# Will this change to a Trainium2 kernel pass its check?

The kernel runs 3 model parts in a row (electra, cnx2, lstm) on the 8 cores of one Trainium2 chip. It is written with Tile and Bass and kept as a source tree under src/, which a build step joins into one file. The check builds it, runs it in the instruction-level simulator with the race detector on, and compares the outputs with a reference. The source before the change passes.

## The change

~~~diff
--- a/src/common/weave.py
+++ b/src/common/weave.py
@@ -31,8 +31,8 @@
             while quanta and name in self.stages:
                 self.step(name)
                 quanta -= 1
-    def race(self):
+    def race(self, quanta):
         while self.stages:
             for name in reversed([*self.stages]):
-                self.step(name)
+                self.window(name, quanta)
 
--- a/src/lstm/chain.py
+++ b/src/lstm/chain.py
@@ -31,10 +31,11 @@
                     side.add(names[c], tail.tail(env, c, projection.ps))
         side.share(EMITS, 3 if i < 4 else 1)
         warm(env, 1 if any(n in side.stages for n in names) else 6)
-        side.share(names, 2)
+        for name in names:
+            side.window(name, 2)
     warm(env, 6)
     projection.step(STEPS - 1)
     side.finish(*EMITS)
     side.add(names[-1], tail.tail(env, len(CHUNKS) - 1, projection.ps))
-    side.race()
+    side.race(2)
 
--- a/src/lstm/tail.py
+++ b/src/lstm/tail.py
@@ -2,6 +2,7 @@
 from src.common.norms import inverse_root
 from src.common.transposes import flip
 from src.common.vectors import column
+from src.common.weave import AWAY
 from src.lstm.config import BANKS, CHUNKS, EPS, HT, KT, OWN, SEQ, slot
 from src.lstm.plan import HID
 def tiles(env, i):
@@ -27,7 +28,7 @@
     nc.vector.tensor_tensor(t("z")[:], ps[:], t("res")[:], ALU.add)
     nc.vector.bn_stats(t("stats")[:], t("z")[:])
     env.exchange.gather(t("all_stats")[:], t("stats")[:], "R p c -> S p R c")
-    yield
+    yield AWAY
     small, zn, znT, out = t("small"), t("zn"), t("znT"), t("hin")
     nc.vector.bn_aggr(small[:, 0:2], t("all_stats")[:].rearrange("p r c -> p (r c)"))
     inverse_root(env, small[:, 2:3], small[:, 1:2], EPS)
@@ -38,7 +39,7 @@
     flip(env, znT[0:64, 1:2, :], [t("znb")[:, 128:192]], BANKS["flip"], nc.vector.tensor_copy)
     pairs = [(out[:, 0:8, :], znT[:, 0, :]), (out[:, 8:12, :], znT[0:64, 1, :])]
     env.exchange.send(pairs, out[:], repeat="R (b u) n -> S (R u) b n", sizes={"u": 16})
-    yield
+    yield AWAY
     for m in range(HT):
         ups = env.arena.turn(BANKS["up"], [128, n], name="lup")
         for kt in range(KT):
~~~

## Review

The diff changes race in src/common/weave.py, replaces share by per-name window calls in src/lstm/chain.py, and yields AWAY in src/lstm/tail.py. This look asks what step, window, share and AWAY do in src/common/weave.py, and so how the stage order changes.

~~~text
$ cat -n src/common/weave.py | sed -n '1,60p'
1	DONE, AWAY = object(), object()
2	def run_all(stage):
3	    for _ in stage:
4	        pass
5	class Side:
6	    def __init__(self):
7	        self.stages = {}
8	    def add(self, name, stage):
9	        assert name not in self.stages, name
10	        self.stages[name] = stage
11	    def step(self, name):
12	        got = next(self.stages[name], DONE)
13	        if got is DONE:
14	            del self.stages[name]
15	        return got
16	    def go(self, name, quanta=1):
17	        for _ in range(quanta):
18	            if name not in self.stages:
19	                return
20	            self.step(name)
21	    def window(self, name, quanta):
22	        for _ in range(quanta):
23	            if name not in self.stages or self.step(name) in (AWAY, DONE):
24	                return
25	    def finish(self, *names):
26	        for name in names:
27	            while name in self.stages:
28	                self.step(name)
29	    def share(self, names, quanta):
30	        for name in names:
31	            while quanta and name in self.stages:
32	                self.step(name)
33	                quanta -= 1
34	    def race(self):
35	        while self.stages:
36	            for name in reversed([*self.stages]):
37	                self.step(name)
~~~

The printed lines show that share spends one budget of quanta over the names in order, finishing one first, while window gives each name its own quanta and stops at AWAY or DONE; race stepped each once, in reverse. This look, following the diff's second hunk, asks how src/lstm/tail.py allocates its tiles and PSUM banks, and where it yields.

~~~text
$ cat -n src/lstm/tail.py | sed -n '1,70p'
1	from src.common.env import ACT, ALU
2	from src.common.norms import inverse_root
3	from src.common.transposes import flip
4	from src.common.vectors import column
5	from src.lstm.config import BANKS, CHUNKS, EPS, HT, KT, OWN, SEQ, slot
6	from src.lstm.plan import HID
7	def tiles(env, i):
8	    return lambda name: env.tile(f"l_{name}_{i}")
9	def bias_row(env, ps, n, bias):
10	    env.nc.tensor.matmul(ps, lhsT=env.tile("ones")[0:1, :n], rhs=bias, start=True, stop=False)
11	class Projection:
12	    def __init__(self, env):
13	        self.env, self.ps = env, None
14	    def step(self, i):
15	        env, nc = self.env, self.env.nc
16	        first, steps = next(c for c in CHUNKS if c[0] <= i < sum(c))
17	        if i == first:
18	            self.ps = env.arena.turn(BANKS["proj"], [steps * SEQ, OWN], name="proj")
19	        out = self.ps[(i - first) * SEQ : (i - first + 1) * SEQ, :]
20	        bias_row(env, out, SEQ, env.tile("l_bo")[:])
21	        for kt in range(KT):
22	            q, b = slot(kt)
23	            nc.tensor.matmul(out, lhsT=env.tile("l_trail")[:, i + 1, q, b, :], rhs=env.tile("l_wo")[:, kt, :], start=False, stop=kt == KT - 1)
24	def tail(env, i, ps):
25	    nc, t, (first, steps) = env.nc, tiles(env, i), CHUNKS[i]
26	    n, rows = steps * SEQ, slice(first * SEQ, (first + steps) * SEQ)
27	    nc.vector.tensor_tensor(t("z")[:], ps[:], t("res")[:], ALU.add)
28	    nc.vector.bn_stats(t("stats")[:], t("z")[:])
29	    env.exchange.gather(t("all_stats")[:], t("stats")[:], "R p c -> S p R c")
30	    yield
31	    small, zn, znT, out = t("small"), t("zn"), t("znT"), t("hin")
32	    nc.vector.bn_aggr(small[:, 0:2], t("all_stats")[:].rearrange("p r c -> p (r c)"))
33	    inverse_root(env, small[:, 2:3], small[:, 1:2], EPS)
34	    nc.vector.tensor_scalar(zn[:], t("z")[:], small[:, 0:1], small[:, 2:3], op0=ALU.subtract, op1=ALU.mult)
35	    nc.vector.tensor_tensor(zn[:], zn[:], env.tile("l_g")[:n, :], ALU.mult)
36	    nc.vector.tensor_tensor(t("znb")[:], zn[:], env.tile("l_b")[:n, :], ALU.add)
37	    flip(env, znT[:, 0:1, :], [t("znb")[:, 0:128]], BANKS["flip"], nc.vector.tensor_copy)
38	    flip(env, znT[0:64, 1:2, :], [t("znb")[:, 128:192]], BANKS["flip"], nc.vector.tensor_copy)
39	    pairs = [(out[:, 0:8, :], znT[:, 0, :]), (out[:, 8:12, :], znT[0:64, 1, :])]
40	    env.exchange.send(pairs, out[:], repeat="R (b u) n -> S (R u) b n", sizes={"u": 16})
41	    yield
42	    for m in range(HT):
43	        ups = env.arena.turn(BANKS["up"], [128, n], name="lup")
44	        for kt in range(KT):
45	            nc.tensor.matmul(ups[:], lhsT=env.tile("l_up")[:, kt, m * 128 : (m + 1) * 128], rhs=out[:, kt, :], start=kt == 0, stop=kt == KT - 1)
46	        nc.scalar.activation(t("hid")[:, m, :], ups[:], ACT.Relu, bias=column(env, "l_hid", HID, "lstm_b_mup")[:, m : m + 1])
47	        if n > 32:
48	            env.exchange.gather(t("hall")[:, :, m, :], t("hid")[:, m, :], "R p n -> S p R n")
49	            yield
50	    if n == 32:
51	        env.exchange.gather(t("hall")[:], t("hid")[:], "R p m n -> S p R m n")
52	        yield
53	    ys = env.arena.turn(BANKS["down"], [n, OWN], name="ldown")
54	    bias_row(env, ys[:], n, env.tile("l_bdown")[:])
55	    for m in range(HT):
56	        for r in range(8):
57	            nc.tensor.matmul(ys[:], lhsT=t("hall")[:, r, m, :], rhs=env.tile("l_down")[:, HT * r + m, :], start=False, stop=(m, r) == (HT - 1, 7))
58	        if m < HT - 1:
59	            yield
60	    nc.vector.tensor_tensor(t("y")[:], ys[:], t("z")[:], ALU.add)
61	    every = env.dram["y2"]
62	    env.exchange.collect(every[rows, :], lambda r: every[rows, r * OWN : (r + 1) * OWN], t("y")[:], env.outs[2][rows, :])
~~~

In src/lstm/tail.py the tail takes banks flip, up and down through arena.turn, and it yields at line 59 in the middle of the ldown accumulation, so interleaved tails may both hold ldown. This look, from the BANKS and CHUNKS imports there, asks which bank numbers these names have and how many chunks exist.

~~~text
$ cat -n src/lstm/config.py | sed -n '1,50p'
1	D, GATES, SEQ, STEPS, OWN = 1536, 4, 32, 12, 192
2	GROUPS, WIDE, SLIM = 4, 48, 16
3	KT = 12
4	XK = 6
5	HIDDEN, MINE = 3072, 384
6	HT = MINE // 128
7	EPS = 1e-5
8	SPLIT = ("core_a", "core_b", "hbm")
9	SHARDS = {
10	    "lstm_h0": (None, SPLIT),
11	    "lstm_c0": (None, SPLIT),
12	    "lstm_w_o": (None, SPLIT),
13	    "lstm_b_o": (SPLIT,),
14	    "lstm_g_m": (SPLIT,),
15	    "lstm_b_m": (SPLIT,),
16	    "lstm_w_mup": (None, SPLIT),
17	    "lstm_b_mup": (SPLIT,),
18	    "lstm_w_mdown": (None, SPLIT),
19	    "lstm_b_mdown": (SPLIT,),
20	}
21	CHUNKS = ((0, 4), (4, 4), (8, 3), (11, 1))
22	BANKS = {"prepare": (5, 6), "gates": (0, 1), "proj": (2, 3), "flip": (4,), "up": (5,), "down": (6,)}
23	def slot(kt):
24	    j, t = divmod(kt, 3)
25	    return (2 * j + t, 0) if t < 2 else (2 * j, 1)
~~~

The same tail lines leave open how its stages are interleaved by the second hunk of the diff. This look, from that hunk, asks in src/lstm/chain.py when each tail is added, when names are stepped, and what else runs between.

~~~text
$ cat -n src/lstm/chain.py | sed -n '1,60p'
1	from src.cnx2 import emit
2	from src.common.env import ACT
3	from src.common.warm import warm
4	from src.electra import emit as e_emit
5	from src.electra.config import SECOND
6	from src.lstm import recur, tail
7	from src.lstm.config import CHUNKS, STEPS
8	EMITS = ("cnx2 emit", "electra emit a", "electra emit b")
9	def run(env):
10	    side, projection = env.side, tail.Projection(env)
11	    side.finish("electra b")
12	    env.nc.scalar.preload_act_table(ACT.Sigmoid)
13	    side.finish("lstm prepare")
14	    side.add("cnx2 emit", emit.emit(env))
15	    side.add("electra emit b", e_emit.emit(env, SECOND))
16	    side.add("unpack", emit.unpack(env))
17	    warm(env, 4)
18	    side.go("unpack")
19	    env.stream.advance("l_xin_2")
20	    names = [f"tail {c}" for c in range(len(CHUNKS))]
21	    ps = recur.drive(env, 0)
22	    for i in range(STEPS):
23	        recur.step(env, i, ps)
24	        side.go("unpack", 1)
25	        if i + 1 < STEPS:
26	            ps = recur.drive(env, i + 1)
27	        if i > 0:
28	            projection.step(i - 1)
29	            for c, (first, steps) in enumerate(CHUNKS):
30	                if first + steps == i:
31	                    side.add(names[c], tail.tail(env, c, projection.ps))
32	        side.share(EMITS, 3 if i < 4 else 1)
33	        warm(env, 1 if any(n in side.stages for n in names) else 6)
34	        side.share(names, 2)
35	    warm(env, 6)
36	    projection.step(STEPS - 1)
37	    side.finish(*EMITS)
38	    side.add(names[-1], tail.tail(env, len(CHUNKS) - 1, projection.ps))
39	    side.race()
~~~

BANKS gives down the single bank 6, up 5 and flip 4. Counted by yields, race(2) has tail 3 open ldown in its fourth step and, in the same round, tail 2 open ldown in its sixth, before tail 3 ends. The down hazard turns on turn; this look asks where turn is defined and called.

~~~text
$ grep -rnE 'def turn|\.turn\(' src
src/electra/project.py:15:    ps = env.arena.turn(PROJECT["qk"], [128, part.cols], name="qk")
src/electra/rows.py:31:    ps = env.arena.turn(part.banks["up"], [128, GROUP, n], name="up")
src/electra/attend.py:7:        ps = env.arena.turn(part.banks["scores"], [128, 2, 512], name="scores")
src/electra/attend.py:22:        ps = env.arena.turn(part.banks["keys"], [128, part.cols], name="keys")
src/electra/attend.py:31:        ps = env.arena.turn(part.banks["mix"], [n, 4, 65], name="mix")
src/electra/load.py:29:    vectors.turn(env, "e_chan", PROJECT["vectors"])
src/cnx2/mlp.py:15:    ps = [env.arena.turn(BANKS["up"], [128, 8, OWN], name="up") for _ in range(HT)]
src/cnx2/mlp.py:50:        banks = [env.arena.turn(BANKS["down"], [128, n], name="down") for _ in piece]
src/cnx2/conv.py:9:    u = env.arena.turn(BANKS["piece"], [128, len(piece), OWN], name="conv")
src/cnx2/fold.py:8:    ps = env.arena.turn(BANKS["piece"], [128, len(piece), got.shape[3]], name="fold")
src/cnx2/load.py:24:    vectors.turn(env, "c_chan", BANKS["prepare"])
src/cnx2/load.py:26:    vectors.turn(env, "c_hid", BANKS["prepare"])
src/common/arena.py:50:    def turn(self, banks, shape, dtype=F32, name="turn"):
src/common/transposes.py:5:    ps = env.arena.turn(banks, [width, len(blocks), n + n % 2], BF16, name="flip")
src/common/vectors.py:17:def turn(env, name, banks):
src/common/vectors.py:32:    ps = env.arena.turn(banks, [128, tiles], name="bias")
src/common/norms.py:38:                self.mean = self.env.arena.turn(self.banks, [128, n], name="mean")
src/common/norms.py:47:        v = env.arena.turn(self.banks, [n, 1], name="var")
src/common/norms.py:55:        self.rstd = env.arena.turn(self.banks, [128, n], name="rstd")
src/lstm/recur.py:13:    ps = env.arena.turn(BANKS["gates"], [128, GATES, WIDE], name="gates")
src/lstm/tail.py:18:            self.ps = env.arena.turn(BANKS["proj"], [steps * SEQ, OWN], name="proj")
src/lstm/tail.py:43:        ups = env.arena.turn(BANKS["up"], [128, n], name="lup")
src/lstm/tail.py:53:    ys = env.arena.turn(BANKS["down"], [n, OWN], name="ldown")
src/lstm/load.py:35:    vectors.turn(env, "l_hid", BANKS["prepare"])
~~~

The result showed turn defined at src/common/arena.py:50, and the ldown call at src/lstm/tail.py:53 among its callers. This look asks what turn does with the earlier tile of a bank: whether it frees it at once.

~~~text
$ cat -n src/common/arena.py | sed -n '1,62p'
1	import concourse.bass as bass
2	from src.common.env import BF16, F32
3	SBUF_BYTES = 207 * 1024
4	BANK_BYTES = 2048
5	BANKS = 8
6	SIZE = {BF16: 2, F32: 4}
7	def width(shape, dtype):
8	    n = SIZE[dtype]
9	    for d in shape[1:]:
10	        n *= d
11	    return -(-n // 32) * 32
12	def lay_out(plan, order):
13	    at = {stage: i for i, stage in enumerate(order)}
14	    placed, offsets = [], {}
15	    for name, (shape, dtype, first, last) in sorted(plan.items(), key=lambda kv: (-width(*kv[1][:2]), kv[0])):
16	        a, b, w = at[first], at[last], width(shape, dtype)
17	        assert a <= b, name
18	        busy = sorted((lo, hi) for lo, hi, c, d in placed if not (d < a or b < c))
19	        spot = 0
20	        for lo, hi in busy:
21	            if spot + w <= lo:
22	                break
23	            spot = max(spot, hi)
24	        offsets[name] = spot
25	        placed.append((spot, spot + w, a, b))
26	        assert spot + w <= SBUF_BYTES, f"{name}: SBUF is full at {spot + w}"
27	    return offsets, max(hi for _, hi, _, _ in placed)
28	class Arena:
29	    def __init__(self, tc, stack, plan, order):
30	        self.plan, self.tiles, self.lasting = plan, {}, {}
31	        self.offsets, self.used = lay_out(plan, order)
32	        self.sbuf = stack.enter_context(tc.tile_pool(name="arena", bufs=1))
33	        self.psum = stack.enter_context(tc.tile_pool(name="banks", bufs=1, space=bass.MemoryType.PSUM))
34	        self.turns = {}
35	    def tile(self, name):
36	        if name not in self.tiles:
37	            shape, dtype, _, _ = self.plan[name]
38	            self.tiles[name] = self.sbuf.tile(list(shape), dtype, name=name, tag=name, offset=self.offsets[name])
39	        return self.tiles[name]
40	    def bank(self, at, shape, dtype=F32, name="bank"):
41	        assert at * BANK_BYTES + width(shape, dtype) <= BANKS * BANK_BYTES
42	        return self.psum.tile(list(shape), dtype, name=f"{name}_{at}", tag=f"{name}_{at}_{self.count()}", offset=at * BANK_BYTES)
43	    def fixed(self, key, at, shape, dtype=F32):
44	        if key not in self.lasting:
45	            self.lasting[key] = self.bank(at, shape, dtype, name=key)
46	        return self.lasting[key]
47	    def count(self):
48	        self.turns["n"] = self.turns.get("n", 0) + 1
49	        return self.turns["n"]
50	    def turn(self, banks, shape, dtype=F32, name="turn"):
51	        k = self.turns[banks] = self.turns.get(banks, -1) + 1
52	        return self.bank(banks[k % len(banks)], shape, dtype, name)
~~~

src/common/arena.py:40-52 shows that turn frees nothing: each call makes a freshly tagged PSUM tile at the bank's fixed offset, so two ldown tiles would lie on the same bytes of bank 6. This look asks where the libraries handle tiles of explicit offset that overlap, and what a release waits for.

~~~text
$ grep -rnE 'overlap|explicit offset|offset is not None|[Rr]elease.*(last|tile)|[Dd]eadlock' docs
(library or docs, not printed)
~~~

The grep pointed to docs/trainium-docs/programming-models/02-tile.md, lines 48 and 62, where hand-placed tiles may overlap, a tile's first write waits for the last use of tiles written earlier on its bytes, and some overlaps end the compile. This look asks what happens there when the earlier tile is written again after the later tile's first write.

~~~text
$ cat -n docs/trainium-docs/programming-models/02-tile.md | sed -n '46,66p'
(library or docs, not printed)
~~~

The page showed that the later tile's first write waits for the last use of tiles written earlier there. Emission order decides it, so this look, from Side's methods, asks who else in src/ steps stages, and whether instructions keep written order.

~~~text
$ grep -rnE 'side\.|manual_schedule|TileContext|schedul|tile_critical|Side\(|priority' src
src/main.py:3:from src.schedule import SHARDS, run
src/electra/chain.py:43:    side.add("electra attend b", attend_b(env))
src/electra/chain.py:44:    side.add("cnx2 diagonals 0", c_load.diagonals(env, 0))
src/electra/chain.py:45:    side.add("cnx2 diagonals 1", c_load.diagonals(env, 1))
src/electra/chain.py:47:        side.go("cnx2 diagonals 0", k in (0, 1, 3, 4))
src/electra/chain.py:51:    side.finish("cnx2 diagonals 0")
src/electra/chain.py:52:    side.go("electra attend b")
src/electra/chain.py:55:    side.add("electra b", rest_of_b(env))
src/cnx2/chain.py:17:        env.side.go(name, quanta)
src/cnx2/chain.py:31:    env.side.add("electra emit a", e_emit.emit(env, FIRST))
src/schedule.py:59:    env.exchange, env.stream, env.side = Exchange(env), Stream(env), Side()
src/schedule.py:62:    with tc.manual_schedule():
src/schedule.py:75:        env.side.add("lstm prepare", l_load.prepare(env))
src/common/stream.py:20:        with self.env.tc.tile_critical(name=f"stream_{self.turn}", done=done):
src/common/pipeline.py:49:        with self.env.tc.tile_critical(name=f"{self.name}_{name}", done=done):
src/lstm/chain.py:11:    side.finish("electra b")
src/lstm/chain.py:13:    side.finish("lstm prepare")
src/lstm/chain.py:14:    side.add("cnx2 emit", emit.emit(env))
src/lstm/chain.py:15:    side.add("electra emit b", e_emit.emit(env, SECOND))
src/lstm/chain.py:16:    side.add("unpack", emit.unpack(env))
src/lstm/chain.py:18:    side.go("unpack")
src/lstm/chain.py:24:        side.go("unpack", 1)
src/lstm/chain.py:31:                    side.add(names[c], tail.tail(env, c, projection.ps))
src/lstm/chain.py:32:        side.share(EMITS, 3 if i < 4 else 1)
src/lstm/chain.py:33:        warm(env, 1 if any(n in side.stages for n in names) else 6)
src/lstm/chain.py:34:        side.share(names, 2)
src/lstm/chain.py:37:    side.finish(*EMITS)
src/lstm/chain.py:38:    side.add(names[-1], tail.tail(env, len(CHUNKS) - 1, projection.ps))
src/lstm/chain.py:39:    side.race()
~~~

The grep shows manual_schedule at src/schedule.py:62, and tail names stepped just in src/lstm/chain.py at lines 33 to 39, apart from a variable name at src/cnx2/chain.py:17. This look asks how far manual_schedule reaches and whether the LSTM chain runs inside it.

~~~text
$ cat -n src/schedule.py | sed -n '25,95p'
25	ORDER = ["start", "c_load", "e_project", "e_attend_a", "e_rows_a", *C_STAGES, *L_STAGES, "end"]
26	PLAN = consts.PLAN | E_PLAN | C_PLAN | L_PLAN
27	LATE = {"e_attend_b": "c_up_0", "e_rows_b": "c_emit", "e_emit_a": "l_recur", "e_emit_b": "l_recur", "c_emit_": "l_recur"}
28	def settle(plan):
29	    early = {"e_attend_b": "e_rows_a", "e_rows_b": "e_rows_a", "e_emit_a": "c_conv_0", "e_emit_b": "c_conv_0", "c_emit": "c_fold_1"}
30	    return {name: (shape, dtype, early.get(first, first), LATE.get(last, last)) for name, (shape, dtype, first, last) in plan.items()}
31	def plan_loads(env):
32	    ll = l_load.loads(env)
33	    small, now = e_load.loads(env)
34	    env.stream.vectors(small + c_load.vector_loads(env))
35	    env.stream.vectors_later = {"e_got_a": ll["small"]}
36	    env.stream.load(now)
37	    rest = c_load.loads(env, 0) + c_load.loads(env, 1) + ll["in"] + ll["back"] + ll["out"] + ll["up"] + ll["down"]
38	    sizes = {"e_got_a": 3.6, "c_edges": 1.2, "c_hall_0_2": 0.6, "c_sizes_0": 0.5, "c_got_0_2": 1.3, "c_hall_1_2": 0.8, "c_sizes_1": 0.5}
39	    env.stream.plan({key: (mb * 1e6, LIMIT) for key, mb in sizes.items()} | {"l_xin_2": (0, 300_000)}, rest)
40	def open_first_round(env):
41	    y0 = env.dram["y0"] = env.nc.dram_tensor("y0_rows", [640, 512], BF16)
42	    names = ["e_got_a", "c_edges", "e_got_b", "c_sizes_0", "c_sizes_1"]
43	    names += [f"c_{t}_{b}_{p}" for t in ("hall", "got") for b in range(2) for p in range(len(PIECES))]
44	    env.exchange.open(3 + 2 * (2 * len(PIECES) + 1) + 1, [env.tile(n)[:] for n in names] + [y0[:, :]])
45	def open_second_round(env):
46	    y1 = env.dram["y1"] = env.nc.dram_tensor("y1_rows", [384, 768], BF16)
47	    mine = env.dram["y1_mine"] = env.nc.dram_tensor("y1_mine", [384, 192], BF16)
48	    y2 = env.dram["y2"] = env.nc.dram_tensor("y2_rows", [384, 1536], BF16)
49	    names = ["l_xin_0", "l_xin_1", "l_xin_2", "l_trail", *(f"l_{t}_{i}" for i in range(len(CHUNKS)) for t in ("all_stats", "hin", "hall"))]
50	    env.exchange.open(len(PIECES) + 2 + 1 + STEPS + 1 + sum(4 if steps == 1 else 6 for _, steps in CHUNKS), [env.tile(n)[:] for n in names] + [env.dram["y0"][:, :], y1[:, :], mine[:, :], y2[:, :]], stream="lstm")
51	def next_round(env):
52	    env.exchange.close()
53	    open_second_round(env)
54	    l_recur.share_first(env)
55	def run(env, stack):
56	    nc, tc = env.nc, env.tc
57	    env.arena = Arena(tc, stack, settle(PLAN), ORDER)
58	    print("SBUF bytes per partition:", env.arena.used)
59	    env.exchange, env.stream, env.side = Exchange(env), Stream(env), Side()
60	    env.next_round = lambda: next_round(env)
61	    env.pipes = {name: Pipeline(env, name) for name in ("chain", "side")}
62	    with tc.manual_schedule():
63	        e_load.first(env)
64	        consts.make(env)
65	        warm(env, 11)
66	        env.ranks = {"sync": nc.sync.partition_id(), "vector": nc.vector.partition_id(), "gpsimd": nc.gpsimd.partition_id()}
67	        e_project.set_ones(env)
68	        c_load.edges(env)
69	        c_mlp.clear_edges(env)
70	        l_load.clear_pads(env)
71	        open_first_round(env)
72	        plan_loads(env)
73	        e_chain.run(env)
74	        c_chain.run(env)
75	        env.side.add("lstm prepare", l_load.prepare(env))
76	        l_chain.run(env)
77	        env.exchange.close()
~~~

The grep of docs pointed to line 206 of docs/trainium-docs/programming-models/02-tile.md, about written orders that cannot run, and src/schedule.py:62 opens manual_schedule. This look asks whether that mode keeps the written order on one engine, and what happens to a slot freed by a later instruction of the same engine.

~~~text
$ cat -n docs/trainium-docs/programming-models/02-tile.md | sed -n '196,212p'
(library or docs, not printed)
~~~

src/schedule.py:62-76 runs l_chain under manual_schedule, and the page says of such a region that the compile ends in a deadlock if an instruction is in need of a pool slot which nothing but a later instruction of its own engine gives back. This look, from src/schedule.py:50, asks whether Exchange's definition assigns semaphores by call order and asserts anything the new order could violate.

~~~text
$ grep -rnE 'class Exchange|def (open|close|gather|send|collect|take|next|post)\(|assert|sem.*(alloc|pop|next|\[)|wait_ge|then_inc' src/common
src/common/arena.py:17:        assert a <= b, name
src/common/arena.py:26:        assert spot + w <= SBUF_BYTES, f"{name}: SBUF is full at {spot + w}"
src/common/arena.py:41:        assert at * BANK_BYTES + width(shape, dtype) <= BANKS * BANK_BYTES
src/common/stream.py:23:                    nc.sync.wait_ge(ring[over % RING], 16 * (over // RING + 1))
src/common/stream.py:25:                nc.sync.dma_start(out=out, in_=in_).then_inc(ring[n % RING], 16)
src/common/weave.py:9:        assert name not in self.stages, name
src/common/exchange.py:5:class Exchange:
src/common/exchange.py:9:    def open(self, sems, landings, stream=None):
src/common/exchange.py:12:    def close(self):
src/common/exchange.py:13:        assert self.taken == len(self.round.sems), (self.taken, len(self.round.sems))
src/common/exchange.py:16:    def send(self, pairs, landing, key=None, **pattern):
src/common/exchange.py:17:        sem, total, sent = self.round.sems[self.taken], 0, self.sent.setdefault(key or landing.tensor.name, [])
src/common/exchange.py:22:        self.round.wait_inc(sem, total, acquire=[landing])
src/common/exchange.py:26:    def gather(self, out, in_, pattern, landing=None, **how):
src/common/exchange.py:30:    def collect(self, landing, spot, in_, out):
src/common/exchange.py:31:        nc, sem = self.env.nc, self.round.sems[self.taken]
src/common/exchange.py:35:        assert len(counts) == 1, counts
src/common/exchange.py:42:                self.round.wait_inc(sem, sum(*counts), acquire=[landing])
src/common/pipeline.py:12:                queue.wait_ge(sem, value)
src/common/pipeline.py:16:        inst.then_inc(self.sems[engine], 1)
src/common/pipeline.py:17:        return self.sems[engine], self.counts[engine]
src/common/pipeline.py:41:        return {(self.sems[e], self.counts[e]): [t[:] for t in tiles.values()] for e, tiles in self.touched.items()}
src/common/pipeline.py:45:        self.sems = {engine: env.tc.alloc_semaphore(f"{name}_{engine}") for engine in ("tensor", "scalar", "vector")}
~~~

The last grep showed Exchange taking semaphores by call order (src/common/exchange.py:17, 31) and asserting the total taken at line 13; it showed no other assertion there that the new order plainly breaks. The verdict is to settle whether overlapping ldown tiles on bank 6 stop the build.

## Verdict

1. The change gives each tail two steps per round, cut short at AWAY. Before, race gave each tail one.

2. With HT = 3, a tail of more than 32 columns opens ldown (src/lstm/tail.py:53) in its sixth step and ends in its eighth. Tail 3 (n = 32) opens it in its fourth and ends in its sixth.

3. Before: share left tail 2 unstarted. The reversed race stepped tail 3 first, so its sixth step preceded tail 2's sixth in the same round, and the ldown tiles never met.

4. Now: tail 2 takes its first step at i = 11. In race round 1, tail 3 takes step 1, tail 2 step 2, then tail 1 steps 7-8, its last. Round 2 is tail 3 step 2, tail 2 steps 3-4. Round 3 is tail 3 steps 3-4, opening ldown, then tail 2 steps 5-6, opening ldown too. Tail 3 steps 5-6 follow in round 4.

5. BANKS["down"] is (6,), and arena.py:40-52 puts both tiles at one offset. Tail 2's first write waits for tail 3's last use, which needs matmuls written later on the tensor engine. manual_schedule (src/schedule.py:62) likely keeps that order, so the wait closes a cycle.

6. Up and flip: lup is opened and read before each yield (lines 43-49), and flip is called within one step. Exchange semaphores follow call order. SBUF lifetimes and the wait_inc internals were not read and stay open, weighing less.

Forecast: deadlock.

## The check

~~~text
tile_stack_electra_cnx2_lstm.py: 37 modules, 1365 lines
E   concourse.bass_interp.DeadlockException: Deadlock detected!
E   Tile ldown_6_4526 (needed by I-4527, InstMatmult from src/lstm/tail.py:11) is waiting for a slot of tag 'ldown_6_146' of pool 'banks' (bufs=1); live tiles on the bytes of that tag's free slots: ldown_6_4500.
E   If tiles on the same bytes must be live at the same time, give one of them other bytes, for example with offset= or a larger ring window.
Core 0 deadlocked waiting for tile slot ldown_6_4526 (space=PSUM, bytes=262144, tag=Some("ldown_6_146_banks_98")) in I-4527
(cores stuck: [0]; every core's waits and its program are in check.log)
1 failed
~~~

## Finding the cause

The check refused ldown_6_4526, whose first writer is bias_row at src/lstm/tail.py:11, while ldown_6_4500 lived on bank 6: the predicted overlap. A second bank for down would cure it; this look asks, from arena.py's fixed and bank methods, which source lines hold bank numbers outright.

~~~text
$ grep -rnE 'BANKS|\.fixed\(|\.bank\(|banks\b.*\(|PROJECT = |banks=|\(7|7,\)' src
src/electra/config.py:28:PROJECT = {"flip": (0, 1, 2), "qk": (3, 4), "v": 5, "vectors": (5, 6)}
src/electra/project.py:22:    ps = env.arena.bank(PROJECT["v"], [128, KEYS, 64], name="v")
src/electra/rows.py:13:    got, norm = t("got")[:].rearrange("p h e -> p (h e)"), ColumnNorm(env, f"e_n1_{part.name}", part.banks["sums"], chan(env, "g_a"), EPS)
src/electra/rows.py:15:    ps = env.arena.bank(part.banks["out"], [128, K, n], name="out")
src/electra/rows.py:45:    ps, last = env.arena.bank(part.banks["down"], [128, K, n], name="down"), (KH - 1, K - 1)
src/electra/rows.py:51:    norm = ColumnNorm(env, f"e_n2_{part.name}", part.banks["sums"], chan(env, "g_m"), EPS)
src/electra/attend.py:14:    row = env.arena.bank(part.banks["row"], [1, part.tiles, 128], name="maxrow")
src/cnx2/config.py:16:BANKS = {"prepare": (5, 6), "piece": (0, 1, 2), "sums": (3, 4), "up": (0, 1, 2), "total": 3, "down": (0, 1, 2, 3, 4)}
src/cnx2/mlp.py:1:from src.cnx2.config import BANKS, CT, HALO, HIDDEN, HT, OWN, PADDED, PIECES, POS, WIN
src/cnx2/mlp.py:15:    ps = [env.arena.turn(BANKS["up"], [128, 8, OWN], name="up") for _ in range(HT)]
src/cnx2/mlp.py:35:    ps = env.arena.bank(BANKS["total"], [128, 8 * HT], name="total")
src/cnx2/mlp.py:50:        banks = [env.arena.turn(BANKS["down"], [128, n], name="down") for _ in piece]
src/cnx2/conv.py:1:from src.cnx2.config import BANKS, EPS, OWN, PIECES, TAPS
src/cnx2/conv.py:5:    return ColumnNorm(env, f"c_n_{b}", BANKS["sums"], chan(env, f"g_a{b}"), EPS)
src/cnx2/conv.py:9:    u = env.arena.turn(BANKS["piece"], [128, len(piece), OWN], name="conv")
src/cnx2/fold.py:1:from src.cnx2.config import BANKS, CT, HALO, OWN, PIECES
src/cnx2/fold.py:8:    ps = env.arena.turn(BANKS["piece"], [128, len(piece), got.shape[3]], name="fold")
src/cnx2/load.py:1:from src.cnx2.config import BANKS, CHANNEL, CT, HALO, HID, POS, TAPS
src/cnx2/load.py:24:    vectors.turn(env, "c_chan", BANKS["prepare"])
src/cnx2/load.py:26:    vectors.turn(env, "c_hid", BANKS["prepare"])
src/cnx2/load.py:36:    vectors.add_through(env, hid(env, f"b_up{b}"), env.tile(f"c_up_{b}"), chan(env, f"b_a{b}", "bf"), BANKS["prepare"])
src/common/warm.py:5:    nc, ps = env.nc, env.arena.fixed("junk", JUNK_BANK, [128, 512], F32)
src/common/warm.py:9:    ps = env.arena.fixed("junk", JUNK_BANK, [128, 512], F32)
src/common/arena.py:5:BANKS = 8
src/common/arena.py:41:        assert at * BANK_BYTES + width(shape, dtype) <= BANKS * BANK_BYTES
src/common/arena.py:45:            self.lasting[key] = self.bank(at, shape, dtype, name=key)
src/common/arena.py:51:        k = self.turns[banks] = self.turns.get(banks, -1) + 1
src/common/arena.py:52:        return self.bank(banks[k % len(banks)], shape, dtype, name)
src/common/transposes.py:5:    ps = env.arena.turn(banks, [width, len(blocks), n + n % 2], BF16, name="flip")
src/lstm/recur.py:2:from src.lstm.config import BANKS, GATES, GROUPS, KT, SEQ, WIDE, XK, slot
src/lstm/recur.py:13:    ps = env.arena.turn(BANKS["gates"], [128, GATES, WIDE], name="gates")
src/lstm/config.py:22:BANKS = {"prepare": (5, 6), "gates": (0, 1), "proj": (2, 3), "flip": (4,), "up": (5,), "down": (6,)}
src/lstm/tail.py:6:from src.lstm.config import BANKS, CHUNKS, EPS, HT, KT, OWN, SEQ, slot
src/lstm/tail.py:19:            self.ps = env.arena.turn(BANKS["proj"], [steps * SEQ, OWN], name="proj")
src/lstm/tail.py:38:    flip(env, znT[:, 0:1, :], [t("znb")[:, 0:128]], BANKS["flip"], nc.vector.tensor_copy)
src/lstm/tail.py:39:    flip(env, znT[0:64, 1:2, :], [t("znb")[:, 128:192]], BANKS["flip"], nc.vector.tensor_copy)
src/lstm/tail.py:44:        ups = env.arena.turn(BANKS["up"], [128, n], name="lup")
src/lstm/tail.py:54:    ys = env.arena.turn(BANKS["down"], [n, OWN], name="ldown")
src/lstm/load.py:4:from src.lstm.config import BANKS, D, GATES, GROUPS, KT, OWN, SEQ, WIDE, XK
src/lstm/load.py:35:    vectors.turn(env, "l_hid", BANKS["prepare"])
~~~

The result showed the LSTM banks at src/lstm/config.py:22 and gates turned at src/lstm/recur.py:13. Bank 0 is a candidate second bank for down once the last gates are read; this look asks where recur.step stops using its gates tile.

~~~text
$ cat -n src/lstm/recur.py | sed -n '1,70p'
1	from src.common.env import ACT, ALU
2	from src.lstm.config import BANKS, GATES, GROUPS, KT, SEQ, WIDE, XK, slot
3	def share_first(env):
4	    env.nc.vector.transpose(env.tile("l_hT")[:, 0, :], env.tile("l_h")[:])
5	    send(env, 0)
6	def send(env, i):
7	    out = env.tile("l_trail")[:, i].rearrange("p q b s -> p q (b s)")
8	    env.exchange.gather(out, env.tile("l_hT")[:, i % 2, :], "R (q u) c -> S (R u) q c", sizes={"u": 16}, key=f"state {i}")
9	def spots(ps):
10	    return [(ps[SEQ * j : SEQ * (j + 1)], slice(WIDE * j, WIDE * (j + 1))) for j in range(GROUPS)]
11	def drive(env, i):
12	    nc, x, w_in, b_in = env.nc, env.tile("l_x"), env.tile("l_in"), env.tile("l_bin")
13	    ps = env.arena.turn(BANKS["gates"], [128, GATES, WIDE], name="gates")
14	    for out, cols in spots(ps):
15	        nc.tensor.matmul(out, lhsT=env.tile("ones")[0:1, :SEQ], rhs=b_in[:, :, cols], start=True, stop=False)
16	    for k in range(XK):
17	        for out, cols in spots(ps):
18	            nc.tensor.matmul(out, lhsT=x[:, k, i * SEQ : (i + 1) * SEQ], rhs=w_in[:, k, :, cols], start=False, stop=False)
19	    return ps
20	def step(env, i, ps):
21	    nc, trail, back = env.nc, env.tile("l_trail"), env.tile("l_back")
22	    for kt in range(KT):
23	        q, b = slot(kt)
24	        for out, cols in spots(ps):
25	            mm = nc.tensor.matmul(out, lhsT=trail[:, i, q, b, :], rhs=back[:, kt, :, cols], start=False, stop=kt == KT - 1)
26	            env.exchange.read_early(mm, f"state {i}")
27	    act, gc, tmp, h, hT = (env.tile(f"l_{n}") for n in ("act", "gc", "tmp", "h", "hT"))
28	    nc.scalar.activation(act[:, 0:2], ps[:, 0:2], ACT.Sigmoid)
29	    nc.scalar.activation(gc[:, 0], ps[:, 2], ACT.Tanh)
30	    nc.scalar.activation(act[:, 2], ps[:, 3], ACT.Sigmoid)
31	    nc.vector.tensor_tensor(tmp[:, 0:2], act[:, 0:2], gc[:], ALU.mult)
32	    nc.vector.tensor_tensor(gc[:, 1], tmp[:, 0], tmp[:, 1], ALU.add)
33	    nc.scalar.activation(tmp[:, 2], gc[:, 1], ACT.Tanh)
34	    nc.vector.tensor_tensor(h[:, :WIDE], act[:, 2], tmp[:, 2], ALU.mult)
35	    nc.vector.transpose(hT[:, (i + 1) % 2, :], h[:])
36	    send(env, i + 1)
~~~

The grep of banks showed warm holding JUNK_BANK for good under the key junk, without its number. This look asks for that number and for any PSUM use by the emit stages and unpack, which src/lstm/chain.py:24-37 names as well.

~~~text
$ grep -rnE 'JUNK_BANK|def emit|def unpack|flip\(|nc\.tensor\.' src
src/electra/project.py:11:        flip(env, xT[:, :, t * 128 : (t + 1) * 128], [x[:, t, k * 128 : (k + 1) * 128] for k in range(K)], PROJECT["flip"], copy)
src/electra/project.py:17:        nc.tensor.matmul(ps[:], lhsT=w[:, k, :], rhs=xT[:, k, at], start=k == 0, stop=k == K - 1)
src/electra/project.py:24:        nc.tensor.matmul(ps[:, t, :], lhsT=env.tile("ones")[0:1, :], rhs=env.tile("e_bv")[:], start=True, stop=False)
src/electra/project.py:26:            nc.tensor.matmul(ps[:, t, :], lhsT=xT[:, k, t * 128 : (t + 1) * 128], rhs=w[:, k, :], start=False, stop=k == K - 1)
src/electra/rows.py:14:    flip(env, t("mixT")[:], [got[:, k * 128 : (k + 1) * 128] for k in range(K)], part.banks["flip"], nc.vector.tensor_copy)
src/electra/rows.py:18:            nc.tensor.matmul(ps[:, c, :], lhsT=env.tile("e_wo")[:, k, c * 128 : (c + 1) * 128], rhs=t("mixT")[:, k, :], start=k == 0, stop=k == K - 1)
src/electra/rows.py:48:            nc.tensor.matmul(ps[:, c, :], lhsT=down[:, k, c * 128 : (c + 1) * 128], rhs=t("hid")[:, k, :], start=(k, c) == (0, 0), stop=(k, c) == last)
src/electra/attend.py:10:            nc.tensor.matmul(ps[:, h, :320], lhsT=q[0:64, lo : lo + 128], rhs=k[0:64, h * 320 : (h + 1) * 320], start=True, stop=True)
src/electra/attend.py:16:        nc.tensor.transpose(row[:, t, :], m[:, t : t + 1], env.tile("ident32")[:])
src/electra/attend.py:23:        nc.tensor.matmul(ps[:], lhsT=k[:, t * 128 : (t + 1) * 128], rhs=q[:, part.col : part.col + part.cols], start=True, stop=True)
src/electra/attend.py:35:                nc.tensor.matmul(ps[:, s, :], lhsT=p[:, t, at : at + n], rhs=v[:, t, :], start=t == 0, stop=t == KEYS - 1)
src/electra/load.py:33:    flip(env, b_up[:].unsqueeze(1), [env.tile("e_bup_rows")[:]], PROJECT["vectors"], env.nc.vector.tensor_copy)
src/electra/emit.py:9:def emit(env, part):
src/electra/emit.py:11:    flip(env, y[:].rearrange("p (k c) -> p k c", c=128), [yT[:, k, :] for k in range(K)], (5, 6), nc.scalar.copy)
src/cnx2/mlp.py:20:                mm = nc.tensor.matmul(ps[m][:], lhsT=w[:, k, m * 128 : (m + 1) * 128], rhs=h[:, :, k - piece[0], :], start=k == 0, stop=k == CT - 1)
src/cnx2/mlp.py:36:    nc.tensor.matmul(ps[:], lhsT=env.tile("ones32")[:], rhs=t("sizes")[:].rearrange("p r c -> p (r c)"), start=True, stop=True)
src/cnx2/conv.py:12:            nc.tensor.matmul(u[:, i, :], lhsT=diag[:, c * TAPS + j, :], rhs=win[:, c, j : j + OWN], start=j == 0, stop=j == TAPS - 1)
src/cnx2/fold.py:10:        mm = nc.tensor.matmul(ps[:], lhsT=env.tile("ident")[:], rhs=got[:, r], start=r == 0, stop=r == 7)
src/cnx2/emit.py:7:def unpack(env):
src/cnx2/emit.py:13:def emit(env):
src/cnx2/emit.py:16:        flip(env, rows[:, half].rearrange("p (k c) -> p k c", c=128), [y[:, k, :] for k in range(CT)], (5, 6), nc.scalar.copy)
src/common/warm.py:2:JUNK_BANK = 7
src/common/warm.py:5:    nc, ps = env.nc, env.arena.fixed("junk", JUNK_BANK, [128, 512], F32)
src/common/warm.py:7:        nc.tensor.matmul(ps[:, :cols], lhsT=env.tile("ones")[:], rhs=env.tile("junk")[:, :cols], start=True, stop=True)
src/common/warm.py:9:    ps = env.arena.fixed("junk", JUNK_BANK, [128, 512], F32)
src/common/warm.py:11:        env.nc.tensor.matmul(ps[:, : rhs.shape[-1]], lhsT=env.tile("ones")[:], rhs=rhs, start=True, stop=True)
src/common/transposes.py:2:def flip(env, out, blocks, banks, copy, rows=None):
src/common/transposes.py:7:        nc.tensor.transpose(ps[:, k, :n], block, env.tile("ident")[:n, :n])
src/common/vectors.py:20:    flip(env, bf[:], blocks, banks, env.nc.vector.tensor_copy)
src/common/vectors.py:35:            nc.tensor.matmul(ps[:, m : m + 1], lhsT=w[:, k, m * 128 : (m + 1) * 128], rhs=bias[:, k : k + 1], start=k == 0, stop=k == steps - 1)
src/common/pipeline.py:24:            inst = self.env.nc.tensor.matmul(out, lhsT=lhsT, rhs=rhs, start=start, stop=stop)
src/common/norms.py:39:            nc.tensor.matmul(self.mean[:], lhsT=self.env.tile("ones")[:], rhs=ub[:, k, :], start=k == 0, stop=k == count - 1)
src/common/norms.py:49:            nc.tensor.matmul(v[:], lhsT=sq[:, k, :], rhs=env.tile("ones")[:, 0:1], start=k == 0, stop=k == tiles - 1)
src/common/norms.py:57:            nc.tensor.matmul(self.rstd[:], lhsT=split[:, h : h + 1].broadcast_to([n, 128]), rhs=env.tile("ident")[:n, :n], start=h == 0, stop=h == 1)
src/lstm/recur.py:15:        nc.tensor.matmul(out, lhsT=env.tile("ones")[0:1, :SEQ], rhs=b_in[:, :, cols], start=True, stop=False)
src/lstm/recur.py:18:            nc.tensor.matmul(out, lhsT=x[:, k, i * SEQ : (i + 1) * SEQ], rhs=w_in[:, k, :, cols], start=False, stop=False)
src/lstm/recur.py:25:            mm = nc.tensor.matmul(out, lhsT=trail[:, i, q, b, :], rhs=back[:, kt, :, cols], start=False, stop=kt == KT - 1)
src/lstm/tail.py:11:    env.nc.tensor.matmul(ps, lhsT=env.tile("ones")[0:1, :n], rhs=bias, start=True, stop=False)
src/lstm/tail.py:24:            nc.tensor.matmul(out, lhsT=env.tile("l_trail")[:, i + 1, q, b, :], rhs=env.tile("l_wo")[:, kt, :], start=False, stop=kt == KT - 1)
src/lstm/tail.py:38:    flip(env, znT[:, 0:1, :], [t("znb")[:, 0:128]], BANKS["flip"], nc.vector.tensor_copy)
(43 lines in all)
~~~

JUNK_BANK is 7, the listed emits flip on banks 5 and 6, and recur.step ends its gates reads at line 30 before tails are stepped at i = 11. This look, from HID's import, asks in src/lstm/plan.py whether SBUF lifetimes separate the chunks, which now overlap more.

~~~text
$ grep -rnE . src/lstm/plan.py
1:from src.common.env import BF16, F32
2:from src.common.vectors import rows_plan
3:from src.lstm.config import CHUNKS, GATES, HT, KT, MINE, OWN, SEQ, STEPS, WIDE, XK
4:HID = [("lstm_b_mup", 1)]
5:PLAN = rows_plan("l_hid", HID, MINE, "c_load", "l_tail")
6:PLAN |= {
7:    **{f"l_xin_{p}": ([128, 8, 2, 48], BF16, "c_fold_1", "l_recur") for p in range(3)},
8:    "l_x": ([128, XK, 384], BF16, "c_fold_1", "l_recur"),
9:    "l_in": ([128, XK, GATES, OWN], BF16, "c_load", "l_recur"),
10:    "l_in2": ([128, XK, GATES, OWN], BF16, "c_load", "c_fold_1"),
11:    "l_back": ([128, KT, GATES, OWN], BF16, "c_load", "l_recur"),
12:    "l_bin": ([1, GATES, OWN], BF16, "c_load", "l_recur"),
13:    "l_wo": ([128, KT, OWN], BF16, "c_load", "l_tail"),
14:    "l_bo": ([1, OWN], BF16, "c_load", "l_tail"),
15:    "l_up": ([128, KT, MINE], BF16, "c_load", "l_tail"),
16:    "l_down": ([128, 8 * HT, OWN], BF16, "c_load", "l_tail"),
17:    "l_bdown": ([1, OWN], BF16, "c_load", "l_tail"),
18:    "l_g": ([128, OWN], BF16, "c_load", "l_tail"),
19:    "l_b": ([128, OWN], BF16, "c_load", "l_tail"),
20:    "l_c0": ([128, WIDE], BF16, "c_load", "c_fold_1"),
21:    "l_gc": ([128, 2, WIDE], F32, "c_load", "l_recur"),
22:    "l_h": ([128, 64], BF16, "c_load", "l_recur"),
23:    "l_hT": ([128, 2, 64], BF16, "c_load", "l_recur"),
24:    "l_trail": ([128, STEPS + 1, 8, 2, SEQ], BF16, "c_fold_1", "l_tail"),
25:    "l_act": ([128, 3, WIDE], F32, "l_recur", "l_recur"),
26:    "l_tmp": ([128, 3, WIDE], F32, "l_recur", "l_recur"),
27:}
28:for i, (_, steps) in enumerate(CHUNKS):
29:    n = steps * SEQ
30:    PLAN |= {
31:        f"l_res_{i}": ([n, OWN], BF16, "c_fold_1", "l_tail"),
32:        f"l_z_{i}": ([n, OWN], F32, "l_recur", "l_tail"),
33:        f"l_stats_{i}": ([n, 6], F32, "l_recur", "l_tail"),
34:        f"l_all_stats_{i}": ([n, 8, 6], F32, "c_fold_1", "l_tail"),
35:        f"l_small_{i}": ([n, 4], F32, "l_recur", "l_tail"),
36:        f"l_zn_{i}": ([n, OWN], F32, "l_recur", "l_tail"),
37:        f"l_znb_{i}": ([n, OWN], BF16, "l_recur", "l_tail"),
38:        f"l_znT_{i}": ([128, 2, n], BF16, "l_recur", "l_tail"),
39:        f"l_hin_{i}": ([128, KT, n], BF16, "c_fold_1", "l_tail"),
40:        f"l_hid_{i}": ([128, HT, n], BF16, "l_recur", "l_tail"),
(44 lines in all)
~~~

The plan showed that the listed per-chunk tiles last until l_tail, so they do not separate or shorten the chunks' SBUF lifetimes; its last four lines were not read. This patch asks whether a second bank for down removes the refused slot wait.

The message names ldown_6_4526, first written by bias_row (src/lstm/tail.py:11), waiting on bank 6 for the live ldown_6_4500. With race(2), round 3 steps tail 3 through its third and fourth steps, which opens ldown and yields after m = 0. Tail 2 then takes steps five and six and opens its own ldown. BANKS["down"] is (6,) at src/lstm/config.py:22, so both lie on bank 6. Tail 3's remaining matmuls come in round 4, behind tail 2's blocked matmul on the tensor engine. Counted by steps, the window loop in src/lstm/chain.py, which gives tail 2 its first step at i = 11, makes the two overlap even with the old race; race(2) with the old share would have tail 3 end before tail 2 opens ldown. With (6, 0) successive openings, by tails 0, 1, 3 and 2, take banks 6, 0, 6 and 0. Tail 1 opens at i = 11, after recur.step has read the last gates.

~~~diff
--- a/src/lstm/config.py
+++ b/src/lstm/config.py
@@ -19,7 +19,7 @@
     "lstm_b_mdown": (SPLIT,),
 }
 CHUNKS = ((0, 4), (4, 4), (8, 3), (11, 1))
-BANKS = {"prepare": (5, 6), "gates": (0, 1), "proj": (2, 3), "flip": (4,), "up": (5,), "down": (6,)}
+BANKS = {"prepare": (5, 6), "gates": (0, 1), "proj": (2, 3), "flip": (4,), "up": (5,), "down": (6, 0)}
 def slot(kt):
     j, t = divmod(kt, 3)
     return (2 * j + t, 0) if t < 2 else (2 * j, 1)
~~~

The build likely gets past the slot wait, since tail 3's ldown lies on bank 6 and tail 2's on bank 0, and gates are no longer allocated when bank 0 is first taken. The run and the comparison likely pass; the changed exchange order is the remaining doubt.

~~~text
tile_stack_electra_cnx2_lstm.py: 37 modules, 1365 lines
Relative error of output 0 in the simulator: 2.749e-03
Relative error of output 1 in the simulator: 4.247e-03
Relative error of output 2 in the simulator: 5.148e-03
1 passed
~~~

## Why

Counted by steps, the window loop in src/lstm/chain.py gives tail 2 its first step at i = 11. In round 3 of race(2), tail 3 opens ldown and yields after m = 0; tail 2 then opens its own ldown. BANKS["down"] was (6,), so both lay on bank 6, and tail 3's remaining matmuls were written behind tail 2's first. The build stopped with ldown_6_4526 waiting for a slot while ldown_6_4500 was live. The patch changed only BANKS["down"], to (6, 0), which puts the two on different banks, and the check passed. No run isolates which line of the change brought the tiles together.

Two ldown tiles open together on one bank failed; ldown tiles finished before the next opened on their bank, or open together on different banks, held.

Read before the verdict: src/common/weave.py:1-60, src/lstm/tail.py:1-70, src/lstm/config.py:1-50, src/lstm/chain.py:1-60, src/common/arena.py:1-62, docs/trainium-docs/programming-models/02-tile.md:46-66, src/schedule.py:25-95, docs/trainium-docs/programming-models/02-tile.md:196-212.
